# Will this change to a Trainium2 kernel pass its check?

The kernel runs 3 model parts in a row (pythia1b, helium, granmoe) on the 8 cores of one Trainium2 chip. It is written with Tile and Bass and kept as a source tree under src/, which a build step joins into one file. The check builds it, runs it in the instruction-level simulator with the race detector on, and compares the outputs with a reference. The source before the change passes.

## The change

~~~diff
--- a/src/common/rows.py
+++ b/src/common/rows.py
@@ -1,21 +1,21 @@
 from src.common import evacuate, transpose
 from src.common.names import P
 Q = 96
-def turn_one(k, s, own, tensors, *marks):
+def turn_one(k, s, own, tensors, *marks, engine=None):
     bank = k.banks.next(s)
     done = transpose.into(k, bank, [(bank.b[0:Q, P * t:P * (t + 1)], own[:, Q * t:Q * (t + 1)]) for t in range(2)], P, *marks)
     for t, rows in enumerate(tensors):
-        s.frees(evacuate.copy(k, k.nc.vector, bank, done, rows[:, 0], bank.b[0:Q, P * t:P * (t + 1)]), rows)
+        s.frees(evacuate.copy(k, engine or k.nc.vector, bank, done, rows[:, 0], bank.b[0:Q, P * t:P * (t + 1)]), rows)
     s.frees(done, own)
 def send_one(k, tensors):
     k.x.send_home([rows[:] for rows in tensors], lambda r: [(rows[:, r], rows[:, 0]) for rows in tensors])
-def turn(k, s, own, which, rows, out, *marks):
+def turn(k, s, own, which, rows, out, *marks, engine=None):
     nc, n = k.nc, len(which)
     bank = k.banks.next(s)
     pairs = [(bank.b[0:Q, P * (n * t + i):P * (n * t + i + 1)], own[j][:, Q * t:Q * (t + 1)]) for t in range(2) for i, j in enumerate(which)]
     done = transpose.into(k, bank, pairs, P, *marks)
     src = bank.b[0:Q, 0:2 * P * n].rearrange("p (t f) -> p t f", t=2)
-    there = evacuate.copy(k, nc.vector, bank, done, out, src)
+    there = evacuate.copy(k, engine or nc.vector, bank, done, out, src)
     s.frees(done, *(own[j] for j in which))
     s.frees(there, rows)
 def send(k, dst, src):
--- a/src/helium/fold.py
+++ b/src/helium/fold.py
@@ -16,6 +16,14 @@
     s.frees(done, p.recv[j])
     s.frees(there, p.own[j], row)
     return there
+def tile_on_dve(k, s, j):
+    p, nc, acc, row = k.he, k.nc, k.py.acc[0], k.py.own[1][j]
+    first, m = fold.parts_on_dve(k, acc, p.recv[j])
+    m = k.dve.up(nc.vector.tensor_tensor(out=acc[:, 0, :], in0=acc[:, 0, :], in1=acc[:, 1, :], op=ALU.add), after=m)
+    there = k.dve.up(nc.vector.tensor_tensor(out=p.own[j][:], in0=acc[:, 0, :], in1=row[:], op=ALU.add), after=m)
+    s.frees(first, p.recv[j])
+    s.frees(there, p.own[j], row, acc)
+    return there
 def arrived(k, s):
     p = k.he
     s.frees(k.pool.up(k.nc.gpsimd.tensor_copy(out=p.seen[:], in_=p.recv[1][0:1, 0, 0:16])), p.seen, p.recv[1])
--- a/src/schedule.py
+++ b/src/schedule.py
@@ -21,7 +21,7 @@
     with tc.manual_schedule():
         setup.early(k)
         first_loads(k)
-        k.x = Exchange(k, [t[:] for t in targets] + [t[:, :, :, :] for t in (k.py.late_rows, k.he.all_rows)], 17)
+        k.x = Exchange(k, [t[:] for t in targets] + [t[:, :, :, :] for t in (k.py.late_rows, k.he.all_rows)], 18)
         first_rows(k)
         attention_and_late_rows(k)
         late_exchange(k)
@@ -79,7 +79,9 @@
         down.grid(k, s, LATE, EVEN)
     k.x.scatter_parts(p.recv[LATE][0][:], p.part[LATE][0][:])
     with Section(k) as s:
-        down.tiles(k, s, LATE, ODD)
+        wait(k.nc.sync, down.tiles(k, s, LATE, ODD[:1]))
+        k.stream.run(s, granmoe_load.cache(k, "v"), 2)
+        down.tiles(k, s, LATE, ODD[1:])
     k.x.scatter_parts(p.recv[LATE][1][:], p.part[LATE][1][:])
 def late_exchange(k):
     p = k.py
@@ -146,38 +148,41 @@
     scalar = k.nc.scalar
     with Section(k) as s:
         scalar.preload_act_table(ACT.Sqrt)
-        turned = keys.pairs(k, s, range(6))
-        early = fold.tile_on_dve(k, s, EARLY, 0)
+        turned = keys.pairs(k, s, range(4))
         helium_fold.last_rows(k, s)
-        turned += keys.pairs(k, s, range(6, 12))
-        rows.turn_one(k, s, p.own[EARLY][0], p.first_rows, early)
+        turned += keys.pairs(k, s, range(4, 12))
     k.x.send(k.gr.y1[:], he.own24[:], repeat="R p t -> S p R t")
     with Section(k) as s:
         helium_down.tiles(k, s, range(9, 16, 2))
     k.x.scatter_parts(he.recv[1][:], he.part[1][:])
-    rows.send_one(k, p.first_rows)
-    with Section(k) as s:
-        down.tiles(k, s, EARLY, ODD[4:5], scalar)
+    with Section(k) as s:
         h, squared = granmoe_norm.rows(k, s)
-        wait(k.nc.sync, h)
-        k.stream.run(s, granmoe_load.cache(k, "v"))
         root = granmoe_norm.root(k, s, squared)
         there = granmoe_project.emit(k, s, h, root)
-        down.tiles(k, s, EARLY, ODD[5:6], scalar)
+        down.tiles(k, s, EARLY, ODD[4:5], scalar)
         new, marks = granmoe_project.turn(k, s, there)
-        down.tiles(k, s, EARLY, ODD[6:], scalar)
+        early = fold.tile_on_dve(k, s, EARLY, 0)
+        folded = helium_fold.tile_on_dve(k, s, 0)
+        down.tiles(k, s, EARLY, ODD[5:], scalar)
+        rows.turn_one(k, s, p.own[EARLY][0], p.first_rows, early, engine=scalar)
         helium_fold.arrived(k, s)
+    rows.send_one(k, p.first_rows)
     k.x.scatter_parts(p.recv[EARLY][1][:], p.part[EARLY][1][:])
+    with Section(k) as s:
+        there = granmoe_scores.emit(k, s, turned, *marks)
+        rows.turn(k, s, he.own, (0,), he.rows, he.rows[:, :, 0, 0:128], folded, engine=scalar)
+    rows.send(k, he.all_rows[:, :, :, 0:128], he.rows[:, :, :, 0:128])
+    with Section(k) as s:
+        folded = helium_fold.tile(k, s, 1)
+        there = granmoe_mix.turn(k, s, there)
+        wait(k.nc.sync, there)
+        rows.turn(k, s, he.own, (1,), he.rows, he.rows[:, :, 0, 128:256], folded, engine=scalar)
+    rows.send(k, he.all_rows[:, :, :, 128:256], he.rows[:, :, :, 128:256])
     rows.store(k, [ENG.SP], [*rows.both(k.nc.sync, p.rows[LATE], p.late_rows, out[0][192:384, :]),
                             *rows.half(k.nc.sync, [t[:] for t in p.first_rows], out[0][0:192, :], 0)])
     with Section(k) as s:
-        there = granmoe_scores.emit(k, s, turned, *marks)
-        folded = [helium_fold.tile(k, s, j) for j in range(2)]
-        there = granmoe_mix.turn(k, s, there)
-        rows.turn(k, s, he.own, (0, 1), he.rows, he.rows[:, :, 0], *folded)
         there = granmoe_mix.values(k, s, [there, new])
         output.project(k, s, there)
-    rows.send(k, he.all_rows, he.rows)
     output.send(k)
     with Section(k) as s:
         folded = fold.tile(k, s, EARLY, 1)
@@ -186,7 +191,7 @@
 def ends(k):
     p = k.py
     with Section(k) as s:
-        warm.fill(k, s, 50)
+        warm.fill(k, s, 16)
         output.finish(k, s)
     k.nc.scalar.dma_start(out=k.outs[2][:, :], in_=k.gr.rows[:])
     seen(k)
~~~

## Review

The change moves the granmoe_load.cache "v" stream, the split of keys.pairs and some folds, splits the he.rows send, and raises the Exchange count from 17 to 18. What order of sections and exchanges do lines 1 to 80 of src/schedule.py hold before the change?

~~~text
$ cat -n src/schedule.py | sed -n '1,80p'
1	from src.common import rows, setup, warm
2	from src.common.exchange import Exchange
3	from src.common.kernel import Kernel
4	from src.common.names import ACT, ENG
5	from src.common.order import Section, wait
6	from src.granmoe import keys, load as granmoe_load, mix as granmoe_mix, norm as granmoe_norm, output, project as granmoe_project
7	from src.granmoe import rotation, scores as granmoe_scores
8	from src.granmoe.plan import Plan as GranmoePlan
9	from src.helium import down as helium_down, fold as helium_fold, gate, load as helium_load, norm as helium_norm
10	from src.helium.config import LAST
11	from src.helium.plan import Plan as HeliumPlan
12	from src.pythia1b import down, fold, load, mix, norm, project, scores, tables, up
13	from src.pythia1b.config import EARLY, LATE
14	from src.pythia1b.plan import Plan as PythiaPlan
15	EVEN, ODD = range(0, 16, 2), range(1, 16, 2)
16	def run(tc, ins, outs):
17	    k = Kernel(tc, ins, outs)
18	    setup.place(k)
19	    k.py, k.he, k.gr = PythiaPlan(k), HeliumPlan(k), GranmoePlan(k)
20	    targets = [*k.py.recv[LATE], *k.py.recv[EARLY], *k.py.y, k.gr.y1, *k.he.recv, k.he.recv24, k.gr.recv, *k.py.first_rows, k.py.rows[EARLY]]
21	    with tc.manual_schedule():
22	        setup.early(k)
23	        first_loads(k)
24	        k.x = Exchange(k, [t[:] for t in targets] + [t[:, :, :, :] for t in (k.py.late_rows, k.he.all_rows)], 17)
25	        first_rows(k)
26	        attention_and_late_rows(k)
27	        late_exchange(k)
28	        helium(k)
29	        granmoe(k)
30	        ends(k)
31	        k.x.close()
32	    k.arena.close()
33	def first_loads(k):
34	    with Section(k) as s:
35	        load.rows(k, s)
36	        k.nc.scalar.preload_act_table(ACT.Sqrt)
37	        k.stream.batch(s, k.small[5], load.angles(k) + granmoe_load.angles(k), k.nc.scalar)
38	        k.stream.batch(s, k.small[0], k.vectors[0].loads(), k.nc.sync)
39	        k.stream.batch(s, k.small[1], k.vectors[1].loads(), k.nc.sync)
40	        wait(k.nc.gpsimd, k.mark["x", 2])
41	        s.frees(k.pool.up(k.nc.gpsimd.memset(k.py.seen[:], 0.0)), k.py.seen)
42	def first_rows(k):
43	    load.own_columns(k)
44	    with Section(k) as s:
45	        for name, marks in zip(("w_k", "w_q", "w_v"), (k.stream.run(s, w) for w in load.projections(k))):
46	            for i, mark in enumerate(marks):
47	                k.mark[name, i] = mark
48	        k.stream.run(s, load.weights(k))
49	        vectors, more = norm.emit(k, s)
50	        project.emit(k, s, vectors, more)
51	def attention_and_late_rows(k):
52	    p = k.py
53	    with Section(k) as s:
54	        k.stream.run(s, helium_load.gate_up(k, 0, range(4)))
55	        k.stream.run(s, helium_load.gate_up(k, 0, range(4, 8), 1), 2)
56	        rest = scores.emit(k, s)
57	        k.nc.scalar.preload_act_table(ACT.Gelu_apprx_tanh)
58	        late = up.Late(k, s)
59	        late.steps(2)
60	        project.turn_values(k, s)
61	        for one in rest:
62	            scores.divide(k, s, *one)
63	        late.steps(2)
64	        mix.turn(k, s, LATE)
65	        late.steps(2)
66	        mix.values(k, s, LATE)
67	        late.steps(1)
68	        mix.turn(k, s, EARLY)
69	        late.steps(1)
70	        mix.values(k, s, EARLY)
71	        late.finish()
72	        s.frees(k.mark["scores"], p.q, p.k)
73	    with Section(k) as s:
74	        tables.residual(k, s)
75	        rotation.spread(k, s)
76	    rotation.emit(k)
77	    granmoe_mix.halves(k)
78	    with Section(k) as s:
79	        down.grid(k, s, LATE, EVEN)
80	    k.x.scatter_parts(p.recv[LATE][0][:], p.part[LATE][0][:])
~~~

Lines 24 to 80 printed the order up to the LATE EVEN grid and its scatter; Exchange takes 17 before the change. How does Exchange in src/common/exchange.py count its operations, place its semaphores and order a send against writers of the source?

~~~text
$ cat -n src/common/exchange.py | sed -n '1,39p'
1	from concourse import bass
2	from concourse.replica_groups import get_cc_xor_peer_info
3	from src.common.names import CORES, ENG
4	ALL = [list(range(CORES))]
5	ARMS = 128
6	class Exchange:
7	    def __init__(self, k, targets, slots):
8	        self.k = k
9	        self.guard = k.tc.collective(replica_groups=ALL, shared_outs=targets, sems=slots)
10	        self.cc = self.guard.__enter__()
11	        self.slot = 0
12	    def close(self):
13	        self.guard.__exit__(None, None, None)
14	    def send(self, dst, src, **pattern):
15	        sem = self.cc.sems[self.slot]
16	        self.slot += 1
17	        inc = self.cc.remote_dma_broadcast_einops(dst, src, remote_sem=sem, **pattern)
18	        self.cc.wait_inc(sem, inc, acquire=[dst])
19	    def scatter_parts(self, dst, src):
20	        self.send(dst, src, rearrange="R p S t -> S p R t")
21	    def gather_tiles(self, dst, src):
22	        self.send(dst, src, repeat="R p t -> S p R t")
23	    def send_home(self, whole, pairs):
24	        sem = self.cc.sems[self.slot]
25	        self.slot += 1
26	        for arm in self.k.tc.SwitchCoreId([ENG.Pool], n=ARMS):
27	            rank = arm.logical % CORES
28	            if rank:
29	                peer = get_cc_xor_peer_info(arm.logical, rank)
30	                to = dict(rid=peer.peer_routing_id, pnc=peer.peer_pid, write_sem=sem.sem)
31	                pieces = [([bass.Src(src)], [bass.Dst(dst, **to)]) for dst, src in pairs(rank)]
32	                self.cc.remote_dma_fused([bass.RemoteDMATransfer(dma_engine_mask=peer.peer_dma_mask, pieces=pieces)])
33	            else:
34	                masks = (get_cc_xor_peer_info(arm.logical + r, r).peer_dma_mask for r in range(1, CORES))
35	                self.cc.wait_inc(sem, sum(mask.bit_count() for mask in masks), acquire=whole)
36	    def at_home(self, *engines):
37	        for arm in self.k.tc.SwitchCoreId(engines, n=ARMS):
38	            if arm.logical % CORES == 0:
39	                yield
~~~

Exchange.send takes one sems slot per send at lines 15 to 16 and acquires dst at line 18; send_home acquires whole at line 35. What do Section, frees and wait in src/common/order.py do about the source of a send?

~~~text
$ cat -n src/common/order.py | sed -n '1,57p'
1	class Count:
2	    def __init__(self, tc, name):
3	        self.name, self.sem = name, tc.alloc_semaphore(name)
4	        self.n = 0
5	        self.entry = 0
6	        self.seen = {}
7	    def up(self, inst, after=None, by=1):
8	        if after is not None and after[1] > after[0].entry:
9	            inst.wait_op(after[0].sem, after[1] - after[0].entry, "sem-ge")
10	        inst.then_inc(self.sem, by)
11	        self.n += by
12	        return self, self.n
13	def flat(marks):
14	    for mark in marks:
15	        if isinstance(mark, list):
16	            yield from flat(mark)
17	        elif mark is not None:
18	            yield mark
19	def wait(engine, *marks):
20	    for mark in flat(marks):
21	        count, value = mark
22	        if value > count.entry and value > count.seen.get(engine, 0):
23	            engine.wait_ge(count.sem, value - count.entry)
24	            count.seen[engine] = value
25	class Section:
26	    def __init__(self, k):
27	        self.k, self.done, self.last, self.constants = k, {}, {}, {}
28	    def __enter__(self):
29	        for count in self.k.counts:
30	            count.entry = count.n
31	            count.seen = {}
32	        self.guard = self.k.tc.tile_critical(done=self.done)
33	        self.guard.__enter__()
34	        self.banks = {}
35	        self.k.section = self
36	        return self
37	    def frees(self, mark, *tensors):
38	        count, value = mark
39	        assert value > count.entry, "a mark from before this section"
40	        for t in tensors:
41	            before = self.last.get((t.name, count.name))
42	            self.last[t.name, count.name] = (count, max(value, before[1] if before else 0), t)
43	    def __exit__(self, *exc):
44	        if exc[0] is None:
45	            for bank in self.banks.values():
46	                for mark in flat([bank.free]):
47	                    if mark[1] > mark[0].entry:
48	                        self.frees(mark, bank.tensor)
49	            for count, value, t in self.last.values():
50	                self.done.setdefault((count.sem, value - count.entry), []).append(t[:])
51	            for count in self.k.counts:
52	                if count.n > count.entry:
53	                    self.done.setdefault((count.sem, count.n - count.entry), [])
54	            if self.done:
55	                self.done[next(iter(self.done))].extend(t[:] for t in self.constants.values())
56	            self.k.section = None
57	        return self.guard.__exit__(*exc)
~~~

The exchange lines hold no wait for the source of a send; order.py drops any mark not above entry (lines 8, 22), so cross-section order likely rests on tile_critical and its done dict. The granmoe_load.cache "v" stream moves too: what do the lines of src/granmoe/plan.py place?

~~~text
$ cat -n src/granmoe/plan.py | sed -n '1,33p'
1	from src.common.names import BF, F32, P
2	from src.granmoe.config import K, KEYS, PAIRS, ROWS, RUN
3	class Plan:
4	    def __init__(self, k):
5	        a = k.arena.place
6	        self.w_q = a("tail", 0, "g_w_q", [P, K, P], BF, (0, 10))
7	        self.w_kv = a("tail", 2048, "g_w_kv", [P, K, P], BF, (0, 10))
8	        self.rot = a("tail", 4096, "g_rot", [P, 3, P], BF, (0, 10))
9	        self.sel = a("small", 9472, "g_sel", [P, 2, P], BF, (0, 6))
10	        self.swp = a("small", 9984, "g_swp", [P, 2, P], BF, (0, 6))
11	        self.angles = a("tail", 4864, "g_angles", [P, 64], BF, (5, 6))
12	        self.angle_row = a("tail", 4992, "g_angle_row", [1, 64], BF, (0, 6))
13	        self.w_o = a("mlp", 36864, "g_w_o", [P, 1024], BF, (8, 10))
14	        self.keys = a("hm", 0, "g_keys", [P, 64 * PAIRS * RUN], BF, (8, 9))
15	        self.v = a("att", 5376, "g_v", [P, 64 * (PAIRS * RUN + 1)], BF, (5, 10))
16	        self.halves = a("const", 1856, "g_halves", [P, 2 * ROWS], BF, (0, 11))
17	        self.kt = a("early", 0, "g_kt", [P, PAIRS, KEYS], BF, (9, 10))
18	        self.y1 = a("small", 0, "g_y1", [P, K, ROWS], BF, (0, 11))
19	        self.sq = a("early", 14720, "g_sq", [P, K, ROWS], BF, (10, 10))
20	        self.h = a("early", 15104, "g_h", [P, K, ROWS], BF, (10, 10))
21	        self.root = a("early", 15488, "g_root", [P, ROWS], F32, (10, 10))
22	        self.qkv = a("early", 15584, "g_qkv", [P, 2, ROWS], BF, (10, 10))
23	        self.qb = a("early", 15680, "g_qb", [P, PAIRS * 52], BF, (10, 10))
24	        self.vn = a("early", 21152, "g_vn", [ROWS, P], BF, (10, 10))
25	        self.p = a("early", 21440, "g_p", [48, KEYS], BF, (10, 10))
26	        self.fresh = a("early", 17728, "g_fresh", [ROWS, 48], BF, (10, 10))
27	        self.pt = a("early", 20672, "g_pt", [P, RUN, 48], BF, (10, 10))
28	        self.mix = a("early", 18016, "g_mix", [P, 2, ROWS], BF, (10, 10))
29	        self.y2 = a("early", 18112, "g_y2", [P, K, ROWS], BF, (11, 11))
30	        self.rows = a("early", 18496, "g_rows", [ROWS, 1024], BF, (11, 11))
31	        self.soft = a("early", 20544, "g_soft", [48, 4], F32, (10, 10))
32	        self.diagonal = a("early", 20576, "g_diagonal", [48, 48], BF, (10, 10))
33	        self.recv = a("small", 3072, "g_recv", [P, 8, 192], BF, (0, 11))
~~~

The plan allocates through the arena. How does src/common/arena.py decide that two tiles may share the same bytes?

~~~text
$ cat -n src/common/arena.py | sed -n '1,38p'
1	from concourse import mybir
2	from src.common.names import BF, F32
3	REGIONS = {
4	    "const": 2752,
5	    "late": 12288,
6	    "small": 12064,
7	    "mlp": 73728,
8	    "early": 61504,
9	    "hm": 12352,
10	    "att": 14592,
11	    "hid": 6144,
12	    "part": 12288,
13	    "tail": 5120,
14	}
15	class Arena:
16	    def __init__(self, nc):
17	        self.nc = nc
18	        self.base, at = (nc.sbuf_base + 31) // 32 * 32, 0
19	        self.guard = nc.sbuf_tensor("arena", [128, sum(REGIONS.values())], mybir.dt.uint8)
20	        self.guard.__enter__()
21	        self.start = {}
22	        for name, size in REGIONS.items():
23	            self.start[name] = at
24	            at += size
25	        self.placed = []
26	    def close(self):
27	        self.guard.__exit__(None, None, None)
28	    def place(self, region, at, name, shape, dtype, phases):
29	        size = {BF: 2, F32: 4}[dtype]
30	        for n in shape[1:]:
31	            size *= n
32	        assert at % 32 == 0 and at + size <= REGIONS[region], (name, at, size, REGIONS[region])
33	        lo = self.start[region] + at
34	        for other, a, b, life in self.placed:
35	            if lo < b and a < lo + size:
36	                assert phases[0] > life[1] or life[0] > phases[1], f"{name} {phases} meets {other} {life}"
37	        self.placed.append((name, lo, lo + size, phases))
38	        return self.nc.alloc_sbuf_tensor_at(name, shape, dtype, offset=self.base + lo)
~~~

Arena line 36 asserts only declared phases, and v lies at att 5376 with phases 5 to 10. What does turn in src/granmoe/mix.py free, and under which marks?

~~~text
$ cat -n src/granmoe/mix.py | sed -n '1,48p'
1	from src.common.names import ALU, P
2	from src.common.order import wait
3	from src.granmoe.config import OLD, PAIRS, ROWS, RUN
4	N = 2 * ROWS
5	def halves(k):
6	    t = k.gr.halves
7	    k.nc.gpsimd.memset(t[:], 0.0)
8	    for d in range(2):
9	        k.nc.gpsimd.memset(t[64 * d:64 * d + 64].rearrange("p (i d g) -> p i d g", d=2, g=2)[:, :, d], 1.0)
10	def turn(k, s, there):
11	    nc, p = k.nc, k.gr
12	    bank = k.banks.next(s)
13	    wait(nc.tensor, bank.free, there)
14	    for r in range(RUN):
15	        for d in range(2):
16	            nc.tensor.matmul(bank.f[64 * d:64 * d + 64, N * r:N * (r + 1)], lhsT=p.p[:, 64 * r:64 * r + 64], rhs=p.diagonal[:], start=True, stop=True)
17	    at = N * RUN
18	    done = k.pe.up(nc.tensor.matmul(bank.f[0:ROWS, at:at + N], lhsT=p.p[:, OLD:].to_broadcast([N, ROWS]), rhs=p.diagonal[:], start=True, stop=True))
19	    wait(nc.vector, done)
20	    mask = p.halves[:].unsqueeze(1).to_broadcast([P, RUN, N])
21	    k.dve.up(nc.vector.tensor_tensor(out=p.pt[:], in0=bank.f[:, 0:at].rearrange("p (r n) -> p r n", n=N), in1=mask, op=ALU.mult))
22	    own = k.use(k.ident)[0:ROWS, 0:ROWS].unsqueeze(2).to_broadcast([ROWS, ROWS, 2])
23	    pair = lambda t: t.rearrange("b (c g) -> b c g", g=2)
24	    bank.free = there = k.dve.up(nc.vector.tensor_tensor(out=pair(p.fresh[:]), in0=pair(bank.f[0:ROWS, at:at + N]), in1=own, op=ALU.mult))
25	    s.frees(done, p.p, p.diagonal)
26	    s.frees(there, p.pt, p.fresh, p.halves)
27	    return there
28	def values(k, s, there):
29	    nc, p = k.nc, k.gr
30	    bank = k.banks.next(s)
31	    wait(nc.tensor, bank.free, there)
32	    for i in range(PAIRS):
33	        for o in range(0, RUN, 2):
34	            n, at = min(2, RUN - o), 64 * (RUN * i + o)
35	            nc.tensor.matmul(bank.f[:, 8 * i:8 * i + 4 * n], lhsT=p.v[:, at:at + P], rhs=p.pt[:, o:o + n, 4 * i:4 * i + 4], start=i + o == 0, stop=False, skip_group_check=True)
36	    out = bank.f[:, 0:8 * PAIRS].rearrange("e (i o n) -> e i o n", o=2, n=4)[:, :, 0]
37	    done = k.pe.up(nc.tensor.matmul(out, lhsT=p.vn[:], rhs=p.fresh[:].rearrange("b (i n) -> b i n", n=4), start=False, stop=True, skip_group_check=True))
38	    marks = []
39	    for o, (engine, copy, count) in enumerate(((nc.vector, nc.vector.tensor_copy, k.dve), (nc.scalar, nc.scalar.copy, k.act))):
40	        wait(engine, done)
41	        for g in range(2):
42	            src = bank.f[64 * o:64 * o + 64, 0:8 * PAIRS].rearrange("e (i o d g) -> e i o d g", o=2, d=2, g=2)[:, :, o, :, g]
43	            there = count.up(copy(out=p.mix[64 * g:64 * g + 64, o].rearrange("e (i d) -> e i d", d=2), in_=src))
44	        marks.append(there)
45	        s.frees(there, p.mix)
46	    bank.free = marks
47	    s.frees(done, p.pt, p.v, p.fresh, p.vn)
48	    return marks
~~~

The helium fold uses parts_on_dve with acc. What do the lines of src/pythia1b/fold.py say about counts, acc slices and frees?

~~~text
$ grep -rnE 'fold|acc|recv|tensor_|frees|return|done|there|row' src/pythia1b/fold.py
1:from src.common import evacuate, fold
7:    recv, out, acc = p.recv[half][j], p.own[half][j], p.acc[half]
8:    wait(k.nc.vector, k.mark.get("acc"))
9:    done, m = fold.parts_on_dve(k, acc, recv)
10:    m = k.dve.up(nc.vector.tensor_tensor(out=acc[:, 0, :], in0=acc[:, 0, :], in1=acc[:, 1, :], op=ALU.add), after=m)
11:    there = k.dve.up(nc.vector.scalar_tensor_tensor(out=out[:], in0=acc[:, 0, :], scalar=p.bias[:, j:j + 1], in1=p.xct[:, j, columns(half)], op0=ALU.add, op1=ALU.add), after=m)
12:    k.mark["acc"] = there
13:    s.frees(done, recv)
14:    s.frees(there, out, acc, p.bias, p.xct)
15:    return there
19:    recv, out = p.recv[half][j], p.own[half][j]
20:    done = fold.parts(k, bank, bank.f[:, 0:HALF], [recv[:, r, :] for r in range(8)])
21:    there = evacuate.add_tensor(k, bank, done, out[:], bank.f[:, 0:HALF], p.xct[:, j, columns(half)], p.bias[:, j:j + 1])
22:    s.frees(done, recv)
23:    s.frees(there, out, p.bias, p.xct)
24:    return there
~~~

In pythia1b/fold.py line 8 waits for mark acc and line 12 sets it, while the added helium tile_on_dve reuses acc[0] with no such wait. What do the lines of src/common/fold.py order between the first additions and acc?

~~~text
$ grep -rnE . src/common/fold.py
1:from src.common import matmul
2:from src.common.names import ALU
3:def parts(k, bank, out, parts_, *marks):
4:    return matmul.group(k, bank, out, [(k.use(k.ident)[:], part) for part in parts_], *marks)
5:def parts_on_dve(k, acc, recv):
6:    nc = k.nc
7:    first = k.dve.up(nc.vector.tensor_tensor(out=acc[:], in0=recv[:, 0:4, :], in1=recv[:, 4:8, :], op=ALU.add))
8:    return first, k.dve.up(nc.vector.tensor_tensor(out=acc[:, 0:2, :], in0=acc[:, 0:2, :], in1=acc[:, 2:4, :], op=ALU.add), after=first)
~~~

Line 7 of src/common/fold.py overwrites all of acc with no wait on mark acc. In src, where does mark acc appear?

~~~text
$ grep -rnE 'mark\["acc"\]|mark\.get|after=|wait\((k\.)?nc\.vector' src
src/common/evacuate.py:12:    wait(nc.vector, ready)
src/common/order.py:7:    def up(self, inst, after=None, by=1):
src/common/rms.py:14:    wait(nc.vector, bank.free)
src/common/fold.py:8:    return first, k.dve.up(nc.vector.tensor_tensor(out=acc[:, 0:2, :], in0=acc[:, 0:2, :], in1=acc[:, 2:4, :], op=ALU.add), after=first)
src/common/softmax.py:5:    wait(nc.vector, ready)
src/common/softmax.py:10:        m = k.dve.up(nc.vector.tensor_scalar_mul(stat[:, 0:1], stat[:, 3:4], -scale), after=m)
src/common/softmax.py:16:    wait(nc.vector, m)
src/common/softmax.py:18:    return k.dve.up(nc.vector.tensor_scalar_mul(out, out, stat[:, 2:3]), after=m)
src/common/softmax.py:21:    wait(nc.vector, m)
src/common/softmax.py:23:    return k.dve.up(nc.vector.tensor_scalar_mul(out, ident, stat[:, 2:3]), after=m)
src/pythia1b/norm.py:9:    return k.dve.up(nc.vector.bn_aggr(out=p.var[:, i, :], in_=p.stats[:, i]), after=m)
src/pythia1b/norm.py:14:    m = k.act.up(act.activation(out=p.mv[:, 1, 2:3], in_=p.sums[:, 0:1], func=ACT.Copy, scale=-1.0 / 2048), after=m)
src/pythia1b/norm.py:15:    m = k.act.up(act.activation(out=p.junk[:], in_=p.x[2][:], func=ACT.Square, bias=p.mv[:, 1, 2:3], scale=1.0, accum_out=p.sums[:, 1:2]), after=m)
src/pythia1b/norm.py:39:                more = k.dve.up(dve.tensor_copy(out=t[:, :, ROWS:], in_=cols), after=vectors)
src/pythia1b/norm.py:49:    rooted = k.act.up(nc.scalar.activation(out=p.mv[:, 0, 2:3], in_=p.sums[:, 1:2], func=ACT.Sqrt, bias=eps, scale=1.0 / 2048), after=last)
src/pythia1b/norm.py:51:    k.dve.up(nc.vector.tensor_scalar_mul(p.mv[:, 1, 0:2], p.var[:, :, 0], -1.0), after=first)
src/pythia1b/norm.py:52:    m = k.dve.up(nc.vector.reciprocal(out=p.mv[:, 0, :], in_=p.mv[:, 0, :]), after=rooted)
src/pythia1b/norm.py:53:    m = k.dve.up(nc.vector.tensor_copy(out=p.split[:, :, 0, :], in_=p.mv[:]), after=m)
src/pythia1b/norm.py:54:    m = k.dve.up(nc.vector.tensor_tensor(out=p.split[:, :, 1, :], in0=p.mv[:], in1=p.split[:, :, 0, :], op=ALU.subtract), after=m)
src/pythia1b/norm.py:75:    wait(nc.vector, done, *marks)
src/pythia1b/norm.py:77:    return k.dve.up(nc.vector.tensor_tensor(out=tmp[:, 0:n], in0=tmp[:, 0:n], in1=p.root[:, rows], op=ALU.mult), after=m)
src/pythia1b/tables.py:18:    there = k.dve.up(k.nc.vector.tensor_copy(out=p.up_bias[:, :, 1], in_=setup.columns(k, "pythia1b_b_up", 8)), after=m)
src/pythia1b/project.py:29:    wait(nc.vector, done, k.mark.get(("tmp", slot % 2)))
src/pythia1b/project.py:64:    wait(nc.vector, vectors)
src/pythia1b/fold.py:8:    wait(k.nc.vector, k.mark.get("acc"))
src/pythia1b/fold.py:10:    m = k.dve.up(nc.vector.tensor_tensor(out=acc[:, 0, :], in0=acc[:, 0, :], in1=acc[:, 1, :], op=ALU.add), after=m)
src/pythia1b/fold.py:11:    there = k.dve.up(nc.vector.scalar_tensor_tensor(out=out[:], in0=acc[:, 0, :], scalar=p.bias[:, j:j + 1], in1=p.xct[:, j, columns(half)], op0=ALU.add, op1=ALU.add), after=m)
src/pythia1b/fold.py:12:    k.mark["acc"] = there
src/pythia1b/up.py:44:        wait(nc.vector, done)
src/pythia1b/up.py:47:    m = norm.centre(k, bank, src[:, 0:HALF], done, columns(half), pre, kept[:, 0:1], m, k.mark.get(("pre", f % 4)))
src/pythia1b/rotary.py:11:    wait(nc.gpsimd, there, angles, k.mark.get("turned"))
src/pythia1b/rotary.py:13:    wait(nc.vector, swapped, angles, k.mark.get("turned"))
src/granmoe/mix.py:19:    wait(nc.vector, done)
src/granmoe/output.py:26:    wait(nc.vector, done)
src/granmoe/project.py:10:    wait(nc.vector, done, root)
src/helium/down.py:11:    wait(k.nc.vector, done)
src/helium/norm.py:15:        wait(nc.scalar, k.mark.get(("sq", c % 2)))
src/helium/norm.py:18:        wait(nc.vector, there, total)
src/helium/norm.py:21:            total = k.dve.up(nc.vector.tensor_tensor(out=p.acc[0][:], in0=p.acc[0][:], in1=acc[:], op=ALU.add), after=total)
src/helium/norm.py:23:        total = k.dve.up(nc.vector.tensor_tensor(out=p.sums[:], in0=p.acc[0][:, 0, :], in1=p.acc[0][:, 1, :], op=ALU.add), after=total)
(44 lines in all)
~~~

The grep shows pythia1b/fold.py lines 8 and 12 as the listed uses of mark acc. Does src/helium/fold.py import fold and ALU, and does the unchanged tile use own[1][j] as row?

~~~text
$ cat -n src/helium/fold.py | sed -n '1,21p'
1	from src.common import evacuate, fold
2	from src.common.names import ALU
3	from src.helium.config import ROWS
4	def last_rows(k, s):
5	    p, nc, acc = k.he, k.nc, k.he.acc24
6	    first, m = fold.parts_on_dve(k, acc, p.recv24)
7	    there = k.dve.up(nc.vector.tensor_tensor(out=p.own24[:], in0=acc[:, 0, :], in1=acc[:, 1, :], op=ALU.add), after=m)
8	    s.frees(first, p.recv24)
9	    s.frees(there, p.own24, acc)
10	def tile(k, s, j):
11	    p = k.he
12	    bank = k.banks.next(s)
13	    done = fold.parts(k, bank, bank.f[:, 0:ROWS], [p.recv[j][:, r, :] for r in range(8)])
14	    row = k.py.own[1][j]
15	    there = evacuate.add_tensor(k, bank, done, p.own[j][:], bank.f[:, 0:ROWS], row[:])
16	    s.frees(done, p.recv[j])
17	    s.frees(there, p.own[j], row)
18	    return there
19	def arrived(k, s):
20	    p = k.he
21	    s.frees(k.pool.up(k.nc.gpsimd.tensor_copy(out=p.seen[:], in_=p.recv[1][0:1, 0, 0:16])), p.seen, p.recv[1])
~~~

Lines 1 to 2 of src/helium/fold.py import fold and ALU, and line 14 uses own[1][j] alike. New is the wait of nc.sync on what down.tiles returns, before the v load. Does tiles in src/pythia1b/down.py return a mark of the section?

~~~text
$ cat -n src/pythia1b/down.py | sed -n '1,42p'
1	from src.common import evacuate, matmul
2	from src.common.names import P
3	from src.pythia1b.config import FF_TILES, HALF, HEAD_TILES
4	LAST = 2
5	def operands(k, half, d):
6	    p = k.py
7	    cols = slice(d * P, (d + 1) * P)
8	    pairs = [(p.w_o[:, m, cols], p.mix[half][:, m, :]) for m in range(HEAD_TILES)]
9	    return pairs + [(p.w_down[f // 2][:, f % 2, cols], p.hid[half][f][:]) for f in range(FF_TILES)]
10	def tile(k, s, half, d, engine):
11	    nc, p = k.nc, k.py
12	    bank = k.banks.next(s)
13	    done = matmul.group(k, bank, bank.f[:, 0:HALF], operands(k, half, d))
14	    there = evacuate.copy(k, engine or (nc.scalar if d // 2 % 2 else nc.vector), bank, done, p.part[half][d % 2][:, d // 2, :], bank.f[:, 0:HALF])
15	    s.frees(there, p.part[half][d % 2])
16	    return done
17	def used(k, s, half, done):
18	    p = k.py
19	    s.frees(done, p.w_o, *p.w_down, p.mix[half], *p.hid[half])
20	def tiles(k, s, half, which, engine=None):
21	    for d in which:
22	        done = tile(k, s, half, d, engine)
23	    used(k, s, half, done)
24	    return done
25	def grid(k, s, half, which):
26	    nc, p = k.nc, k.py
27	    made = matmul.Grid(k, s, len(which), HALF)
28	    pairs = [operands(k, half, d) for d in which]
29	    n = len(pairs[0])
30	    for c in range(n - LAST):
31	        for i, both in enumerate(pairs):
32	            made.add(i, *both[c])
33	    for i, both in enumerate(pairs):
34	        for c in range(n - LAST, n):
35	            inst = made.add(i, *both[c], c == n - 1)
36	        if i % 2:
37	            done, r = k.pe.up(inst), which[i - 1] // 2
38	            out, src = p.part[half][which[i] % 2][:, r:r + 2, :], made.bank(i).f[:, 0:2 * HALF].rearrange("p (i t) -> p i t", i=2)
39	            s.frees(evacuate.copy(k, nc.scalar if i // 2 % 2 else nc.vector, made.bank(i), done, out, src), p.part[half][which[i] % 2])
40	    used(k, s, half, done)
41	    made.close()
42	    return done
~~~

Line 24 of down.py returns a matmul mark of the section. The section split puts mix.turn behind scores.emit in a later section: does src/granmoe/scores.py free p.p and p.diagonal itself?

~~~text
$ cat -n src/granmoe/scores.py | sed -n '1,18p'
1	from src.common import softmax
2	from src.common.order import wait
3	from src.granmoe.config import KEYS, PAIRS
4	def emit(k, s, marks, *more):
5	    nc, p = k.nc, k.gr
6	    bank = k.banks.next(s)
7	    out = bank.f[0:48, 0:KEYS]
8	    wait(nc.tensor, bank.free, *more)
9	    for i in range(PAIRS):
10	        wait(nc.tensor, marks[i])
11	        inst = nc.tensor.matmul(out, lhsT=p.qb[:, 48 * i:48 * i + 48], rhs=p.kt[:, i, :], start=i == 0, stop=i == PAIRS - 1)
12	    done = k.pe.up(inst)
13	    there = softmax.powers(k, bank, done, out, p.p[:], p.soft)
14	    there = softmax.diagonal(k, there, p.diagonal[:], k.use(k.ident)[0:48, 0:48], p.soft)
15	    k.mark["g_scores"] = done
16	    s.frees(done, p.qb, p.kt)
17	    s.frees(there, p.p, p.soft, p.diagonal)
18	    return there
~~~

Lines 16 to 17 of src/granmoe/scores.py free p.p, p.soft and p.diagonal, so the split section is covered. Two vector folds on acc[0] stand directly behind each other with no wait on mark acc between them, and the lines read did not state the detector's rule for that case. Does the changed kernel pass the check?

## Verdict

1. The change loads v earlier, splits the scores section and the he.rows send, raises the slots to 18, and folds EARLY 0 and helium 0 on the vector engine through the same acc[0].
2. v: att 5376, phases 5 to 10, passes the arena assertion (arena.py 36). down.tiles returns a matmul mark (down.py 24). The ranges in load.py were not opened; likely safe.
3. Section split: scores.py 16-17 and mix.py 25-26 free what later sections use; older marks are dropped (order.py 8, 22) and tile_critical likely orders the rest.
4. Sends: each send takes one slot (exchange.py 15-16, 24-25); one send more fits 17 to 18. helium_fold.arrived stays before the EARLY scatter. The sliced acquire was not followed; likely fine.
5. acc[0]: before, the pythia fold of EARLY 0 stood in the section of keys.pairs, ahead of helium last_rows, which folds on acc24; it waits for mark acc (pythia1b/fold.py 8) and sets it (12). Now its last addition reads acc[:, 0, :] (line 11), and the next vector instruction, src/common/fold.py 7 from helium tile_on_dve, overwrites acc[:], nor does the helium function read mark acc.
6. This weighs most. For an overwrite after a read the rule was not found, so the hazard stays open. The explicit wait at pythia1b/fold.py 8 suggests the detector likely reports it: a data race.

Forecast: data race.

## The check

~~~text
tile_stack_pythia1b_helium_granmoe.py: 49 modules, 1663 lines
E   concourse.bass_interp.WorkerRaceCondition: Worker process crashed during simulation: 1 (exit code 1), 2 (exit code 1), 3 (exit code 1), 4 (exit code 1), 5 (exit code 1), 6 (exit code 1), 7 (exit code 1), 8 (exit code 1)
E   Worker 1 raised bass_rust.RaceCondition: Single-core race (core 0)
E   WRITE(timed_kernel/acc0_189) without proper synchronization with prior op READ(timed_kernel/acc0_189) which is DVE instruction #232, but this WRITE is only synchronized with DVE instructions through #231.
E   Prior Instruction I-2777 : DVE TensorScalarPtr wait:S[dve]>=227 out=[dt.bfloat16@timed_kernel/own00_184_set:[[192, 128], [1, 192]]] in=[dt.float32@timed_kernel/acc0_189_set:[[768, 128], [1, 192]], dt.float32@timed_kernel/bias_od_138_set:[[2, 128], [1, 1]], dt.bfloat16@timed_kernel/xct_142_set:[[768, 128], [1, 192]]] op0=AluOpType.add reverse0=False op1=AluOpType.add reverse1=False apply_transpose=False is_tensor_scalar_addr=False is_scalar_tensor_tensor=True is_tensor_tensor_scan=False negate_second_output=False  update:S[dve]++1 layer=timed_kernel
E   Current Instruction I-2778 : DVE TensorTensor wait:S[DMAHOSTGEN0_88]>=48 out=[dt.float32@timed_kernel/acc0_189_set:[[768, 128], [1, 768]]] in=[dt.bfloat16@timed_kernel/h_recv0_224_set:[[1536, 128], [1, 768]], dt.bfloat16@timed_kernel/h_recv0_224_set+768:[[1536, 128], [1, 768]]] op=AluOpType.add  update:S[dve]++1 layer=timed_kernel
E   Prior READ AP: PhysicalAccessPattern(ap=[[768, 128], [1, 192]], offset=0, dtype=dt.float32, dynamic_ap_info=None, memref='timed_kernel/acc0_189', memsetref='timed_kernel/acc0_189_set', shape_register=None, bass_ap=None)
E   Current WRITE AP: PhysicalAccessPattern(ap=[[768, 128], [1, 768]], offset=0, dtype=dt.float32, dynamic_ap_info=None, memref='timed_kernel/acc0_189', memsetref='timed_kernel/acc0_189_set', shape_register=None, bass_ap=None)
E   Shadow view of prior READ:1777
E   Shadow view of current WRITE:1773
E   Prior Instruction Traceback:
E     File "test_sim_stack_pythia1b_helium_granmoe.py", line 1161, in test_tile_stack_pythia1b_helium_granmoe
E       _rtest()
E     File "test_sim_stack_pythia1b_helium_granmoe.py", line 867, in test_tile_stack_pythia1b_helium_granmoe
E       _ret = tile_stack_pythia1b_helium_granmoe_kernel(tc, ins, outs)
E     File "src/main.py:15, in tile_stack_pythia1b_helium_granmoe_kernel
E       schedule__run(tc, ins, outs)
E     File "src/schedule.py:29, in schedule__run
E       schedule__granmoe(k)
E     File "src/schedule.py:164, in schedule__granmoe
E       early = pythia1b_fold__tile_on_dve(k, s, pythia1b_config__EARLY, 0)
E     File "src/pythia1b/fold.py:11, in pythia1b_fold__tile_on_dve
E       there = k.dve.up(nc.vector.scalar_tensor_tensor(out=out[:], in0=acc[:, 0, :], scalar=p.bias[:, j:j + 1], in1=p.xct[:, j, pythia1b_config__columns(half)], op0=common_names__ALU.add, op1=common_names__ALU.add), after=m)
E   Current Instruction Traceback:
E     File "test_sim_stack_pythia1b_helium_granmoe.py", line 1161, in test_tile_stack_pythia1b_helium_granmoe
E       _rtest()
E     File "test_sim_stack_pythia1b_helium_granmoe.py", line 867, in test_tile_stack_pythia1b_helium_granmoe
E       _ret = tile_stack_pythia1b_helium_granmoe_kernel(tc, ins, outs)
E     File "src/main.py:15, in tile_stack_pythia1b_helium_granmoe_kernel
E       schedule__run(tc, ins, outs)
E     File "src/schedule.py:29, in schedule__run
E       schedule__granmoe(k)
E     File "src/schedule.py:165, in schedule__granmoe
E       folded = helium_fold__tile_on_dve(k, s, 0)
E     File "src/helium/fold.py:21, in helium_fold__tile_on_dve
E       first, m = common_fold__parts_on_dve(k, acc, p.recv[j])
E     File "src/common/fold.py:7, in common_fold__parts_on_dve
E       first = k.dve.up(nc.vector.tensor_tensor(out=acc[:], in0=recv[:, 0:4, :], in1=recv[:, 4:8, :], op=common_names__ALU.add))
E   caused by RuntimeError: in instruction I-2778: OpDebugInfo(OpDebugInfoData { op_name: None, tensorizer_id: None, filename: Some("tile_stack_pythia1b_helium_granmoe.py"), lineno: Some(682), bass_funcname: Some("common_fold__parts_on_dve"), kernel_name: Some("test_tile_stack_pythia1b_helium_granmoe:timed_kernel"), 
E   (The other workers' errors are in this exception's `raised`, and on stderr.)
1 failed
~~~

## Finding the cause

The answer was a data race: acc0 is read by DVE instruction 232 and written by the next one, synchronized through 231. Does a wait on mark acc before the helium addition cure this report, and what does the check print after it?

The message names acc0: the READ by I-2777 (src/pythia1b/fold.py line 11, DVE instruction 232) and the WRITE by I-2778 (src/common/fold.py line 7, from src/helium/fold.py line 21). The write is synchronized with DVE instructions through 231. The added lines 164 and 165 of src/schedule.py place the two folds directly behind each other on the vector engine, and the new helium tile_on_dve takes acc[0] as its accumulator. The pythia fold stores its last mark under acc at line 12 and waits for it at line 8, yet the helium function reads no such mark. I-2778 waits in the output only for a DMA semaphore, so it can overwrite acc[:, 0, :] before the read has been completed in the detector's order.

~~~diff
--- a/src/helium/fold.py
+++ b/src/helium/fold.py
@@ -1,5 +1,6 @@
 from src.common import evacuate, fold
 from src.common.names import ALU
+from src.common.order import wait
 from src.helium.config import ROWS
 def last_rows(k, s):
     p, nc, acc = k.he, k.nc, k.he.acc24
@@ -18,6 +19,7 @@
     return there
 def tile_on_dve(k, s, j):
     p, nc, acc, row = k.he, k.nc, k.py.acc[0], k.py.own[1][j]
+    wait(nc.vector, k.mark.get("acc"))
     first, m = fold.parts_on_dve(k, acc, p.recv[j])
     m = k.dve.up(nc.vector.tensor_tensor(out=acc[:, 0, :], in0=acc[:, 0, :], in1=acc[:, 1, :], op=ALU.add), after=m)
     there = k.dve.up(nc.vector.tensor_tensor(out=p.own[j][:], in0=acc[:, 0, :], in1=row[:], op=ALU.add), after=m)
~~~

The vector engine waits for the mark of the pythia fold before the helium fold overwrites acc0, so this race report should go away. The check likely passes; the sliced acquire of all_rows and the load ranges of v were not read to the end and remain the likely places of any further failure.

~~~text
tile_stack_pythia1b_helium_granmoe.py: 49 modules, 1665 lines
Relative error of output 0 in the simulator: 3.685e-03
Relative error of output 1 in the simulator: 4.500e-03
Relative error of output 2 in the simulator: 4.597e-03
1 passed
~~~

The fix was run again with one part left out at a time (lines of the changed kernel):
- src/helium/fold.py:3: needed; without it: E   NameError: name 'wait' is not defined
- src/helium/fold.py:21: needed; without it: E   concourse.bass_interp.WorkerRaceCondition: Worker process crashed during simulation: 1 (exit code 1), 2 (exit code 1), 3 (exit code 1), 4 (exit code 1), 5 (exit code 1), 6 (exit code 1), 7 (exit c

## Why

The changed src/schedule.py puts two vector folds on acc[0] directly behind each other, at lines 164 and 165. The pythia fold ends in an addition that reads acc[:, 0, :] (src/pythia1b/fold.py line 11). The helium fold then overwrites all of acc through src/common/fold.py line 7 without a wait on mark acc. The run reported a RaceCondition on acc0: the read was DVE instruction 232, and the write was synchronized with DVE instructions only through 231. With wait(nc.vector, k.mark.get("acc")) in src/helium/fold.py the check passed; with that wait left out it failed again with a WorkerRaceCondition.

In these runs, a fold directly behind another on the same accumulator failed without a wait for the earlier fold's last read, and held with a wait on mark acc, as the pythia fold already had before the change.

Read before the verdict: src/schedule.py:1-80, src/common/exchange.py:1-39, src/common/order.py:1-57, src/granmoe/plan.py:1-33, src/common/arena.py:1-38, src/granmoe/mix.py:1-48, src/helium/fold.py:1-21, src/pythia1b/down.py:1-42, src/granmoe/scores.py:1-18.
